# Will this change to a Trainium2 kernel pass its check?

The kernel runs 3 model parts in a row (unet, mamba780, pythia1b) on the 8 cores of one Trainium2 chip. It is written with Tile and Bass and kept as a source tree under src/, which a build step joins into one file. The check builds it, runs it in the instruction-level simulator with the race detector on, and compares the outputs with a reference. The source before the change passes.

## The change

~~~diff
--- a/src/common/exchange.py
+++ b/src/common/exchange.py
@@ -8,10 +8,12 @@
     return k.pool.remote_dma_broadcast_einops(dst, src, remote_sem=arrived, local_sem=local, rearrange=pattern)
 def arrival(k, n, piece):
     return k.sem(f"ag{n % 2}{piece}")
+def sent(k, n):
+    return k.sem(f"agl{n % 2}"), PIECES * (n // 2 + 1)
 def gather160(k, n, buf, wide, fold, cut, sem, value):
     width = wide.shape[1]
     js = width // 128
-    local = k.sem(f"agl{n}")
+    local = k.sem(f"agl{n % 2}")
     def straight(piece, a, b):
         to_all(k, buf[:, 0:8, a:b], wide[:, a:b], "R p t -> S p R t", arrival(k, n, piece), local)
     k.pool.wait_ge(sem, value - 1)
--- a/src/pythia/output.py
+++ b/src/pythia/output.py
@@ -1,4 +1,4 @@
-from src.common.exchange import deal, to_all
+from src.common.exchange import deal, to_rank0
 from src.common.kernel import ALU
 from src.common.stream import issue_by, loaded
 from src.pythia.config import TOK, UP
@@ -37,7 +37,7 @@
     for g in GROUPS:
         deal(k, s["rv"][:, g], s["po"][32 * g : 32 * g + TOK, :], "R (S a) c -> S (R a) c", k.sem("po.r"), k.sem("mg.l"))
 def rows(k, bank):
-    s, pe, v, p = k.sb, k.pe, k.dve, k.pool
+    s, pe, v, n = k.sb, k.pe, k.dve, TOK // 8
     pe.wait_ge(k.sem("po.r"), 64)
     pe.wait_ge(k.sem("w.b"), 32)
     for lhs, rhs in ((s["pick"][0:TOK, 80:112], lambda g: s["rv"][:, g]), (s["ones_bf"][0:2, 0:32], lambda g: s["pbias"][:, 512 * g : 512 * g + 512])):
@@ -47,7 +47,10 @@
     mm.then_inc(k.sem("po.pe"), 1)
     v.wait_ge(k.sem("po.pe"), 2)
     v.tensor_copy(s["y2s"][:], bank[:]).then_inc(k.sem("po.dv"), 1)
-    p.wait_ge(k.sem("po.dv"), 4)
-    for g in GROUPS:
-        to_all(k, s["y2row"][:, 512 * g : 512 * g + 512], s["y2s"][32 * g : 32 * g + TOK // 8, :], "R a c -> S (R a) c", k.sem("po.y"), k.sem("mg.l"))
+    def moves(r):
+        return [(s["y2row"][n * r : n * r + n, 512 * g : 512 * g + 512], s["y2s"][32 * g : 32 * g + n, :]) for g in GROUPS]
+    for eng in (k.pool, k.act):
+        eng.wait_ge(k.sem("po.dv"), 4)
+    issue_by(k.act, k.sem("po.own"), moves(0))
+    to_rank0(k, moves, "po.y")
 
--- a/src/schedule.py
+++ b/src/schedule.py
@@ -1,6 +1,6 @@
 from concourse import mybir
 from src.common import arena, stream
-from src.common.exchange import GAIN, PIECES, arrival, on_rank0_wait, sends_done
+from src.common.exchange import GAIN, arrival, on_rank0_wait, sends_done, sent
 from src.common.kernel import BF
 from src.common.warm import warm
 from src.common.tables import EXP, GELU, SILU, SQRT, load_table
@@ -10,7 +10,7 @@
 from src.unet.config import TAPS
 def after_sends(k, n, *engs):
     for eng in engs:
-        eng.wait_ge(k.sem(f"agl{n}"), PIECES)
+        eng.wait_ge(*sent(k, n))
 def after_gather(k, n, *engs):
     for eng in engs:
         eng.wait_ge(arrival(k, n, "B"), 16 * (n // 2 + 1))
@@ -200,12 +200,13 @@
     rows.stored(k, 1)
     p_output.rows(k, b[0])
     rows.stored(k, 2)
-    k.pool.wait_ge(k.sem("po.y"), 64)
-    for n in range(5):
-        k.pool.wait_ge(k.sem(f"agl{n}"), PIECES)
-    k.pool.wait_ge(k.sem("mg.l"), 16 * 16)
+    k.pool.wait_ge(k.sem("po.own"), 64)
+    on_rank0_wait(k, "po.y", GAIN, "y2.ok")
+    for n in (3, 4):
+        k.pool.wait_ge(*sent(k, n))
+    k.pool.wait_ge(k.sem("mg.l"), 16 * 12)
     k.pool.wait_ge(k.sem("mr.l"), 16 * 3)
-    sends_done(k, 4)
+    sends_done(k, 5)
 def store(k, out, dram):
     with k.tc.If(k.rank(k.sp) == 0):
         k.nc.sync.dma_start(out=out, in_=dram)
@@ -218,7 +219,7 @@
     y1 = [k.nc.dram_tensor(f"y1_rows{j}", [128, 1536], BF) for j in range(3)]
     with arena.section(k, "unet"):
         unet_layer(k)
-    with arena.section(k, "mamba", [("y0.ok", [y0]), *((f"y1.{j}", [y1[j]]) for j in range(3))]):
+    with arena.section(k, "mamba", [("y0.ok", [y0]), *((f"y1.{j}", [y1[j]]) for j in range(3)), ("y2.ok", [])]):
         mamba_stream(k, y0)
         mamba_layer(k, y0)
         pythia_layer(k, y1)
--- a/src/unet/attention.py
+++ b/src/unet/attention.py
@@ -1,4 +1,4 @@
-from src.common.exchange import PIECES
+from src.common.exchange import sent
 from src.common.kernel import ACT, ALU, AXIS
 from src.common.tables import EXP_LN, load_table
 from src.unet import qkv
@@ -102,7 +102,7 @@
     a.activation(s[rec][:], s[rec][:], ACT.Exp, scale=-1.0).then_inc(ln, 1)
     v.wait_ge(ln, 2 + 2 * i)
     if i == 0:
-        v.wait_ge(k.sem("agl2"), PIECES)
+        v.wait_ge(*sent(k, 2))
     v.tensor_tensor(s[h][:], mixed, s[rec][:], ALU.mult).then_inc(k.sem("un.h"), 1)
 def run(k, act_gap):
     load_table(k, EXP_LN)
--- a/src/unet/conv.py
+++ b/src/unet/conv.py
@@ -1,4 +1,4 @@
-from src.common.exchange import PIECES, arrival, gather160
+from src.common.exchange import arrival, gather160, sent
 from src.common.groupnorm import DVE_STEPS, combine, moments, moments_both
 from src.common.kernel import ACT, ALU, BF
 from src.common.stream import loaded
@@ -33,7 +33,7 @@
 def activate(k, n, src0, src1, func):
     s, a, h = k.sb, k.act, k.sem("un.h")
     if n:
-        a.wait_ge(k.sem(f"agl{n - 1}"), PIECES)
+        a.wait_ge(*sent(k, n - 1))
     a.wait_ge(k.sem("gn.dv"), DVE_STEPS * n + 19)
     a.activation(s["h0"][:], src0, func, bias=s["gn_bi"][:, 0:1], scale=s["gn_sc"][:, 0:1]).then_inc(h, 1)
     a.wait_ge(k.sem("gn.dv"), DVE_STEPS * n + 20)
~~~

## Review

The change merges the local send semaphores agl by parity and replaces the last all-core broadcast by sends to rank 0. What does src/common/exchange.py define for to_rank0, sends_done, on_rank0_wait, PIECES and GAIN?

~~~text
$ cat -n src/common/exchange.py | sed -n '1,80p'
1	from concourse.bass import Dst, RemoteDMATransfer
2	from concourse.replica_groups import get_cc_xor_peer_info
3	from src.common.kernel import CORES
4	PIECES = 64
5	def to_all(k, dst, src, pattern, arrived, local, **sizes):
6	    return k.pool.remote_dma_broadcast_einops(dst, src, remote_sem=arrived, local_sem=local, repeat=pattern, sizes=sizes or None)
7	def deal(k, dst, src, pattern, arrived, local):
8	    return k.pool.remote_dma_broadcast_einops(dst, src, remote_sem=arrived, local_sem=local, rearrange=pattern)
9	def arrival(k, n, piece):
10	    return k.sem(f"ag{n % 2}{piece}")
11	def gather160(k, n, buf, wide, fold, cut, sem, value):
12	    width = wide.shape[1]
13	    js = width // 128
14	    local = k.sem(f"agl{n}")
15	    def straight(piece, a, b):
16	        to_all(k, buf[:, 0:8, a:b], wide[:, a:b], "R p t -> S p R t", arrival(k, n, piece), local)
17	    k.pool.wait_ge(sem, value - 1)
18	    straight("A", 0, cut)
19	    k.pool.wait_ge(sem, value)
20	    for h in range(2):
21	        to_all(k, buf[:, 8 + h, 0:width], fold[h : 32 * js : 2, :], "R (j c) t -> S (R c) (j t)", arrival(k, n, "F"), local, j=js)
22	    straight("B", cut, width)
23	def engines(rank):
24	    mask = get_cc_xor_peer_info(rank, rank).peer_dma_mask
25	    return [e for e in range(16) if mask >> e & 1]
26	GAIN = sum(len(engines(r)) for r in range(1, CORES))
27	def to_rank0(k, moves, sem):
28	    for arm in k.pool.switch_core_id(n=128):
29	        r = arm.logical % CORES
30	        if r == 0:
31	            k.pool.nop()
32	            continue
33	        peer = get_cc_xor_peer_info(arm.logical, r)
34	        assert peer.peer_dma_mask == sum(1 << e for e in engines(r))
35	        pieces = [([src], [Dst(dst, rid=peer.peer_routing_id, pnc=peer.peer_pid, write_sem=k.sem(sem))]) for dst, src in moves(r)]
36	        k.pool.remote_dma_fused([RemoteDMATransfer(dma_engine_mask=peer.peer_dma_mask, pieces=pieces)], local_sem=k.sem("p2p"))
37	def on_rank0_wait(k, sem, value, ready):
38	    for arm in k.pool.switch_core_id(n=128):
39	        if arm.logical % CORES == 0:
40	            k.pool.wait_ge(k.sem(sem), value)
41	        else:
42	            k.pool.nop()
43	    k.pool.nop().then_inc(k.sem(ready), 1)
44	def sends_done(k, calls):
45	    for arm in k.pool.switch_core_id(n=128):
46	        r = arm.logical % CORES
47	        if r:
48	            k.pool.wait_ge(k.sem("p2p"), calls * len(engines(r)))
49	        else:
50	            k.pool.nop()
~~~

exchange.py shows that a gather issues four broadcasts on one local semaphore, that to_rank0 builds one fused transfer from moves(r) for each rank but 0, which only gets a nop, and that GAIN sums engine counts over ranks 1 to 7. Which lines of src/ use to_rank0, on_rank0_wait, sends_done, GAIN, p2p, issue_by or gather160?

~~~text
$ grep -rnE 'to_rank0|on_rank0_wait|sends_done|GAIN|p2p|issue_by|gather160|agl|PIECES' src
src/mamba/rows.py:1:from src.common.exchange import GAIN, deal, on_rank0_wait, to_rank0
src/mamba/rows.py:76:    to_rank0(k, moves, f"mo.rows{j}")
src/mamba/rows.py:79:    on_rank0_wait(k, f"mo.rows{j}", GAIN, f"y1.{j}")
src/pythia/output.py:3:from src.common.stream import issue_by, loaded
src/pythia/output.py:12:    issue_by(k.sp, k.sem("w.b"), [(k.sb["pbias"][i : i + 1, :], k.ins[f"pythia1b_{x}"].unsqueeze(0)) for i, x in enumerate(("b_o", "b_down"))])
src/schedule.py:3:from src.common.exchange import GAIN, PIECES, arrival, on_rank0_wait, sends_done
src/schedule.py:13:        eng.wait_ge(k.sem(f"agl{n}"), PIECES)
src/schedule.py:32:    stream.issue_by(k.pool, k.sem("w.qkv"), pythia.attention(k, "q", 0, 8))
src/schedule.py:37:    stream.issue_by(k.act, k.sem("w.v"), unet.value(k))
src/schedule.py:38:    stream.issue_by(k.act, k.sem("w.o"), unet.out(k))
src/schedule.py:42:    stream.issue_by(k.pool, k.sem("w.qkv"), pythia.attention(k, "q", 8, 16))
src/schedule.py:48:    stream.issue_by(k.pool, k.sem("w.dt"), mamba.dt_loads(k))
src/schedule.py:49:    stream.issue_by(k.pool, k.sem("w.qkv"), pythia.attention(k, "v", 0, 8))
src/schedule.py:98:    stream.issue_by(k.pool, k.sem("w.qkv"), pythia.attention(k, "k", 0, 16) + pythia.attention(k, "v", 8, 16))
src/schedule.py:176:    on_rank0_wait(k, "un.rows", GAIN, "y0.ok")
src/schedule.py:205:        k.pool.wait_ge(k.sem(f"agl{n}"), PIECES)
src/schedule.py:208:    sends_done(k, 4)
src/common/stream.py:14:def issue_by(eng, sem, parts):
src/common/exchange.py:4:PIECES = 64
src/common/exchange.py:11:def gather160(k, n, buf, wide, fold, cut, sem, value):
src/common/exchange.py:14:    local = k.sem(f"agl{n}")
src/common/exchange.py:26:GAIN = sum(len(engines(r)) for r in range(1, CORES))
src/common/exchange.py:27:def to_rank0(k, moves, sem):
src/common/exchange.py:36:        k.pool.remote_dma_fused([RemoteDMATransfer(dma_engine_mask=peer.peer_dma_mask, pieces=pieces)], local_sem=k.sem("p2p"))
src/common/exchange.py:37:def on_rank0_wait(k, sem, value, ready):
src/common/exchange.py:44:def sends_done(k, calls):
src/common/exchange.py:48:            k.pool.wait_ge(k.sem("p2p"), calls * len(engines(r)))
src/unet/output.py:1:from src.common.exchange import gather160, to_rank0
src/unet/output.py:15:    gather160(k, 4, s["yT"], s["x0"][:, 0:384], s["x1"], CUT, y, 2)
src/unet/output.py:31:    to_rank0(k, lambda r: [(rows_view(dram)[:, :, MINE * r : MINE * r + MINE], k.sb["xt"][:])], "un.rows")
src/unet/conv.py:1:from src.common.exchange import PIECES, arrival, gather160
src/unet/conv.py:36:        a.wait_ge(k.sem(f"agl{n - 1}"), PIECES)
src/unet/conv.py:42:    gather160(k, n, k.sb[buf], k.sb["h0"][:], k.sb["h1"], CUT, k.sem("un.h"), 2 * n + 2)
src/unet/attention.py:1:from src.common.exchange import PIECES
src/unet/attention.py:105:        v.wait_ge(k.sem("agl2"), PIECES)
src/unet/load.py:3:from src.common.stream import issue_by
src/unet/load.py:20:    issue_by(k.act, k.sem("w.c1"), taps(k, 1, TAPS[2:])[0])
~~~

exchange.py also shows that on_rank0_wait increments its ready semaphore once on every core after the branch. What is the order of waits and sections in src/schedule.py around the end of the kernel?

~~~text
$ cat -n src/schedule.py | sed -n '150,229p'
150	def pythia_layer(k, y1):
151	    b = k.ps
152	    k.sp.wait_ge(k.sem("mo.xp"), 1)
153	    k.sp.wait_ge(k.sem("mg.r24"), 64)
154	    stream.issue(k, pythia.L_PO, pythia.out(k) + pythia.down(k, 0) + pythia.down(k, 1))
155	    m_output.sum24(k, b[6])
156	    rows.partial_send(k, 0)
157	    rows.partial_pe(k, 5, b[1], (k.sem("mg.t"), 3))
158	    rows.copy(k, 5, b[1])
159	    rows.partial_send(k, 1)
160	    p_norm.mean(k, b[6][:, 312:336])
161	    rows.partial_pe(k, 6, b[2], (k.sem("mg.t"), 4))
162	    rows.copy(k, 6, b[2])
163	    p_norm.variance(k, b[6][:, 336:360])
164	    load_table(k, EXP)
165	    rows.partial_pe(k, 7, b[7], rows.copied(k, 0))
166	    rows.partial_pe(k, 8, b[5], rows.copied(k, 1))
167	    p_norm.affine(k, 0, "ha")
168	    p_norm.affine(k, 1, "hm")
169	    p_output.begin(k)
170	    k.pe.wait_ge(*rows.copied(k, 2))
171	    for i, out in enumerate((b[4][:, 0:48], b[4][:, 48:96], b[6][:, 0:48])):
172	        p_qkv.project(k, i, out)
173	    rows.copy(k, 7, b[7])
174	    rows.copy(k, 8, b[5])
175	    rows.partial_send(k, 2)
176	    on_rank0_wait(k, "un.rows", GAIN, "y0.ok")
177	    k.pe.wait_ge(*rows.copied(k, 3))
178	    p_qkv.finish(k, b[4][:, 0:96], b[6][:, 0:48], b[0])
179	    k.pe.wait_ge(*rows.copied(k, 5))
180	    p_attention.scores(k, b[3], b[1])
181	    p_attention.softmax(k, b[1])
182	    rows.squares_scale(k)
183	    ffn.up(k, b[0], range(0, 4))
184	    k.pe.wait_ge(k.sem("pq.dv"), 3)
185	    p_attention.turn(k, b[3], b[4])
186	    p_attention.mix(k, b[6])
187	    ffn.up(k, b[0], range(4, 8))
188	    load_table(k, GELU)
189	    ffn.gelu(k, b[0])
190	    for j, bank in ((0, b[2]), (1, b[7])):
191	        rows.finish(k, j, bank, rows.copied(k, 8))
192	        rows.send(k, y1[j], j)
193	    p_output.partial(k, b[1])
194	    p_output.send(k, b[1])
195	def last_rows(k, y1):
196	    b = k.ps
197	    rows.finish(k, 2, b[5])
198	    rows.send(k, y1[2], 2)
199	    rows.stored(k, 0)
200	    rows.stored(k, 1)
201	    p_output.rows(k, b[0])
202	    rows.stored(k, 2)
203	    k.pool.wait_ge(k.sem("po.y"), 64)
204	    for n in range(5):
205	        k.pool.wait_ge(k.sem(f"agl{n}"), PIECES)
206	    k.pool.wait_ge(k.sem("mg.l"), 16 * 16)
207	    k.pool.wait_ge(k.sem("mr.l"), 16 * 3)
208	    sends_done(k, 4)
209	def store(k, out, dram):
210	    with k.tc.If(k.rank(k.sp) == 0):
211	        k.nc.sync.dma_start(out=out, in_=dram)
212	def run(k):
213	    arena.place(k, unet.PLAN)
214	    arena.place(k, mamba.PLAN)
215	    arena.place(k, pythia.PLAN)
216	    arena.banks(k)
217	    y0 = k.nc.dram_tensor("y0_rows", [512, 1280], BF)
218	    y1 = [k.nc.dram_tensor(f"y1_rows{j}", [128, 1536], BF) for j in range(3)]
219	    with arena.section(k, "unet"):
220	        unet_layer(k)
221	    with arena.section(k, "mamba", [("y0.ok", [y0]), *((f"y1.{j}", [y1[j]]) for j in range(3))]):
222	        mamba_stream(k, y0)
223	        mamba_layer(k, y0)
224	        pythia_layer(k, y1)
225	        last_rows(k, y1)
226	        p_output.biases(k)
227	        k.sp.wait_ge(*stream.loaded(k, pythia.L_DN1))
228	    with k.tc.manual_schedule(engines={mybir.EngineType.SP}):
229	        for half in (slice(0, 640), slice(640, 1280)):
~~~

The grep shows agl in schedule.py lines 13 and 205, conv.py 36 and attention.py 105, and p2p in exchange.py alone; the section takes a list of ready names and DRAM tensors. How does the end of run store y2?

~~~text
$ cat -n src/schedule.py | sed -n '226,260p'
226	        p_output.biases(k)
227	        k.sp.wait_ge(*stream.loaded(k, pythia.L_DN1))
228	    with k.tc.manual_schedule(engines={mybir.EngineType.SP}):
229	        for half in (slice(0, 640), slice(640, 1280)):
230	            store(k, k.outs[0][:, half], y0[:, half])
231	        for j, i in enumerate(rows.BLOCKS):
232	            store(k, k.outs[1][128 * i : 128 * i + 128], y1[j][:, :])
233	        k.nc.sync.dma_start(out=k.outs[2], in_=k.sb["y2row"][:])
~~~

The order at the end of the kernel is rows.stored 0 and 1, p_output.rows, rows.stored 2, then the final waits. What do the full bodies of src/pythia/output.py say about y2s, y2row and biases?

~~~text
$ cat -n src/pythia/output.py | sed -n '1,60p'
1	from src.common.exchange import deal, to_all
2	from src.common.kernel import ALU
3	from src.common.stream import issue_by, loaded
4	from src.pythia.config import TOK, UP
5	from src.pythia.plan import L_DN0, L_DN1, L_PO
6	GROUPS = range(4)
7	def begin(k):
8	    k.dve.tensor_scalar(k.sb["eye8"][:], k.sb["eye"][:], 0.125, None, ALU.mult).then_inc(k.sem("po.dv"), 1)
9	    k.dve.memset(k.sb["mixT"][:, :, TOK:32], 0.0).then_inc(k.sem("po.dv"), 1)
10	def biases(k):
11	    k.sp.wait_ge(k.sem("pf.pe"), 1)
12	    issue_by(k.sp, k.sem("w.b"), [(k.sb["pbias"][i : i + 1, :], k.ins[f"pythia1b_{x}"].unsqueeze(0)) for i, x in enumerate(("b_o", "b_down"))])
13	def partial(k, bank):
14	    s, pe = k.sb, k.pe
15	    def add(g, lhs, rhs, a, b, start=False, stop=False):
16	        n = lhs.shape[1]
17	        return pe.matmul(bank[32 * g : 32 * g + n, a:b], lhs, rhs, start=start, stop=stop, skip_group_check=True, tile_position=(0, 32 * g))
18	    for wait in ((k.sem("po.dv"), 2), (k.sem("pn.ac"), 1), loaded(k, L_PO), (k.sem("pa.dv"), 11)):
19	        pe.wait_ge(*wait)
20	    for m in range(2):
21	        for g in GROUPS:
22	            add(g, s["mixT"][:, m], s["pwo"][:, m, 512 * g : 512 * g + 512], 0, 512, start=(m == 0))
23	    for i in range(4):
24	        for g in GROUPS:
25	            add(g, s["xT"][:, 4 * g + i], s["eye8"][:], 128 * i, 128 * i + 128)
26	    for wait in (loaded(k, L_DN0), loaded(k, L_DN1), (k.sem("pf.ac"), 1)):
27	        pe.wait_ge(*wait)
28	    for j in range(UP):
29	        for g in GROUPS:
30	            mm = add(g, s["hid"][:, j], s["wdown"][:, j, 512 * g : 512 * g + 512], 0, 512, stop=(j == UP - 1))
31	    mm.then_inc(k.sem("po.pe"), 1)
32	def send(k, bank):
33	    s, v, p, dv = k.sb, k.dve, k.pool, k.sem("po.dv")
34	    v.wait_ge(k.sem("po.pe"), 1)
35	    v.tensor_copy(s["po"][:], bank[:]).then_inc(dv, 1)
36	    p.wait_ge(dv, 3)
37	    for g in GROUPS:
38	        deal(k, s["rv"][:, g], s["po"][32 * g : 32 * g + TOK, :], "R (S a) c -> S (R a) c", k.sem("po.r"), k.sem("mg.l"))
39	def rows(k, bank):
40	    s, pe, v, p = k.sb, k.pe, k.dve, k.pool
41	    pe.wait_ge(k.sem("po.r"), 64)
42	    pe.wait_ge(k.sem("w.b"), 32)
43	    for lhs, rhs in ((s["pick"][0:TOK, 80:112], lambda g: s["rv"][:, g]), (s["ones_bf"][0:2, 0:32], lambda g: s["pbias"][:, 512 * g : 512 * g + 512])):
44	        for g in GROUPS:
45	            mm = pe.matmul(bank[32 * g : 32 * g + 32, :], lhs, rhs(g), start=(lhs.shape[0] == TOK), stop=(lhs.shape[0] == 2), skip_group_check=True,
46	                           tile_position=(0, 32 * g))
47	    mm.then_inc(k.sem("po.pe"), 1)
48	    v.wait_ge(k.sem("po.pe"), 2)
49	    v.tensor_copy(s["y2s"][:], bank[:]).then_inc(k.sem("po.dv"), 1)
50	    p.wait_ge(k.sem("po.dv"), 4)
51	    for g in GROUPS:
52	        to_all(k, s["y2row"][:, 512 * g : 512 * g + 512], s["y2s"][32 * g : 32 * g + TOK // 8, :], "R a c -> S (R a) c", k.sem("po.y"), k.sem("mg.l"))
~~~

The change creates po.own and y2.ok and keeps po.y and mg.l in other amounts. Which lines of src/ name y2row, y2s, po.y, mg.l, y2.ok or section?

~~~text
$ grep -rnE 'y2row|y2s|po\.y|mg\.l|\.ok|section|po\.dv|po\.own' src
src/mamba/output.py:38:    here, sent = k.sem("mg.r24"), k.sem("mg.l")
src/mamba/rows.py:10:    deal(k, s["rx"][:, :, 0:1280], s["xt"][:, 0:3], "R (S a) i c -> S a i (R c)", k.sem("mr.x"), k.sem("mg.l"))
src/mamba/rows.py:28:        deal(k, k.sb["ssr"][32 * n : 32 * n + ROWS], k.sb["ssq"][:], "R (S a) i -> S a R i", k.sem("mr.s"), k.sem("mg.l"))
src/pythia/output.py:8:    k.dve.tensor_scalar(k.sb["eye8"][:], k.sb["eye"][:], 0.125, None, ALU.mult).then_inc(k.sem("po.dv"), 1)
src/pythia/output.py:9:    k.dve.memset(k.sb["mixT"][:, :, TOK:32], 0.0).then_inc(k.sem("po.dv"), 1)
src/pythia/output.py:18:    for wait in ((k.sem("po.dv"), 2), (k.sem("pn.ac"), 1), loaded(k, L_PO), (k.sem("pa.dv"), 11)):
src/pythia/output.py:33:    s, v, p, dv = k.sb, k.dve, k.pool, k.sem("po.dv")
src/pythia/output.py:38:        deal(k, s["rv"][:, g], s["po"][32 * g : 32 * g + TOK, :], "R (S a) c -> S (R a) c", k.sem("po.r"), k.sem("mg.l"))
src/pythia/output.py:49:    v.tensor_copy(s["y2s"][:], bank[:]).then_inc(k.sem("po.dv"), 1)
src/pythia/output.py:50:    p.wait_ge(k.sem("po.dv"), 4)
src/pythia/output.py:52:        to_all(k, s["y2row"][:, 512 * g : 512 * g + 512], s["y2s"][32 * g : 32 * g + TOK // 8, :], "R a c -> S (R a) c", k.sem("po.y"), k.sem("mg.l"))
src/pythia/plan.py:12:PLAN += pack("UA", 1280, [("y2row", (TOK, 2048), BF)])
src/pythia/plan.py:19:PLAN += pack("MA", 0, [("rv", (TOK, 4, 512), BF), ("po", (P, 512), BF), ("y2s", (P, 512), BF), ("smx", (TOK, 4), F32)])
src/schedule.py:176:    on_rank0_wait(k, "un.rows", GAIN, "y0.ok")
src/schedule.py:203:    k.pool.wait_ge(k.sem("po.y"), 64)
src/schedule.py:206:    k.pool.wait_ge(k.sem("mg.l"), 16 * 16)
src/schedule.py:219:    with arena.section(k, "unet"):
src/schedule.py:221:    with arena.section(k, "mamba", [("y0.ok", [y0]), *((f"y1.{j}", [y1[j]]) for j in range(3))]):
src/schedule.py:233:        k.nc.sync.dma_start(out=k.outs[2], in_=k.sb["y2row"][:])
src/common/arena.py:27:def section(k, name, ready=(), engines=("pe", "act", "dve", "pool", "sp")):
~~~

Open hazards: the GAIN and p2p counts with four pieces, parity-shared agl waits, and the unconditional read of y2row on ranks 1 to 7 whose other rows may lack a write. What do the moves and waits of src/mamba/rows.py look like, and how many pieces does each transfer there carry?

~~~text
$ cat -n src/mamba/rows.py | sed -n '1,80p'
1	from src.common.exchange import GAIN, deal, on_rank0_wait, to_rank0
2	from src.common.kernel import ALU, AXIS
3	from src.common.roots import by_pool
4	from src.mamba.config import CH, EPS, INNER, ROWS
5	BLOCKS = (2, 1, 0)
6	WHO = "ddadaaaaa"
7	def residual(k):
8	    s, p = k.sb, k.pool
9	    p.wait_ge(k.sem("un.y"), 4)
10	    deal(k, s["rx"][:, :, 0:1280], s["xt"][:, 0:3], "R (S a) i c -> S a i (R c)", k.sem("mr.x"), k.sem("mg.l"))
11	def repeat(k):
12	    k.pool.wait_ge(k.sem("mr.x"), 16)
13	    k.pool.tensor_copy(k.sb["rx"][:, :, 1280:CH], k.sb["rx"][:, :, 0:256]).then_inc(k.sem("mr.dup"), 1)
14	def spread(k, j, bank, *waits):
15	    s, i = k.sb, BLOCKS[j]
16	    for wait in ((k.sem("mr.dup"), 1), *waits):
17	        k.pe.wait_ge(*wait)
18	    for n in range(3):
19	        mm = k.pe.matmul(bank[32 * n : 32 * n + 32, :], s["eye_bf"][0:ROWS, 0:32], s["rx"][:, i, 512 * n : 512 * n + 512], tile_position=(0, 32 * n))
20	    mm.then_inc(k.sem("mr.sp"), 1)
21	    k.act.wait_ge(k.sem("mr.sp"), j + 1)
22	    k.act.copy(s["rxs"][:, i], bank[0:96, :]).then_inc(k.sem("mr.rx"), 1)
23	def squares_begin(k):
24	    k.pool.memset(k.sb["ssr"][:], 1.0)
25	def squares_send(k):
26	    k.pool.wait_ge(k.sem("mg.sq"), 3)
27	    for n in range(3):
28	        deal(k, k.sb["ssr"][32 * n : 32 * n + ROWS], k.sb["ssq"][:], "R (S a) i -> S a R i", k.sem("mr.s"), k.sem("mg.l"))
29	def squares_scale(k):
30	    v, dv, rs = k.dve, k.sem("mr.dv"), k.sb["rs"][:]
31	    v.wait_ge(k.sem("mr.s"), 48)
32	    v.tensor_reduce(rs, k.sb["ssr"][:].rearrange("p r i -> p i r"), AXIS.X, ALU.add).then_inc(dv, 1)
33	    v.wait_ge(dv, 1)
34	    v.tensor_scalar(rs, rs, 1.0 / INNER, EPS, ALU.mult, ALU.add).then_inc(dv, 1)
35	    k.pool.wait_ge(dv, 2)
36	    by_pool(k, rs).then_inc(k.sem("mr.pool"), 1)
37	def copied(k, x):
38	    return k.sem(f"mr.e{WHO[x]}"), WHO[: x + 1].count(WHO[x])
39	def partial_pe(k, x, bank, *waits):
40	    s, pe, i, n = k.sb, k.pe, BLOCKS[x // 3], x % 3
41	    for wait in ((k.sem("mg.t"), 2 + x // 3), *waits):
42	        pe.wait_ge(*wait)
43	    for m in range(3):
44	        mm = pe.matmul(bank[:], s["gT"][:, m, 128 * i : 128 * i + 128], s["wor"][:, m, 512 * n : 512 * n + 512], start=(m == 0), stop=(m == 2))
45	    mm.then_inc(k.sem("mr.pe"), 1)
46	def copy(k, x, bank):
47	    j, n = x // 3, x % 3
48	    eng = {"a": k.act, "d": k.dve}[WHO[x]]
49	    dst = (k.sb["pb"][:, j] if j < 2 else k.sb["pb2"][:])[:, 512 * n : 512 * n + 512]
50	    eng.wait_ge(k.sem("mr.pe"), x + 1)
51	    (eng.copy if WHO[x] == "a" else eng.tensor_copy)(dst, bank[:]).then_inc(copied(k, x)[0], 1)
52	def partial_send(k, j):
53	    k.pool.wait_ge(k.sem("mg.r24"), 64)
54	    for x in range(3 * j, 3 * j + 3):
55	        k.pool.wait_ge(*copied(k, x))
56	    src = k.sb["pb"][:, j] if j < 2 else k.sb["pb2"][:]
57	    deal(k, k.sb["rb"][:, BLOCKS[j]], src, "R (S a) c -> S (R a) c", k.sem(f"mr.r{j}"), k.sem("mr.l"))
58	def finish(k, j, bank, *waits):
59	    s, pe, v, i = k.sb, k.pe, k.dve, BLOCKS[j]
60	    for wait in ((k.sem(f"mr.r{j}"), 16), *waits):
61	        pe.wait_ge(*wait)
62	    for n in range(3):
63	        mm = pe.matmul(bank[32 * n : 32 * n + 32, :], s["pick"][:, 0:32], s["rb"][:, i, 512 * n : 512 * n + 512], tile_position=(0, 32 * n))
64	    mm.then_inc(k.sem("mr.fin"), 1)
65	    for wait in ((k.sem("mr.fin"), j + 1), (k.sem("mr.pool"), 1), (k.sem("mr.rx"), 3)):
66	        v.wait_ge(*wait)
67	    v.scalar_tensor_tensor(s["yb"][0:96, i], bank[0:96, :], s["rs"][:, i : i + 1], s["rxs"][:, i], ALU.mult, ALU.add).then_inc(k.sem("mr.y"), 1)
68	def send(k, dram, j):
69	    out = dram.rearrange("(s a) c -> s a c", s=8)
70	    def moves(r):
71	        return [(out[r, :, 512 * n : 512 * n + 512], k.sb["yb"][32 * n : 32 * n + ROWS, BLOCKS[j]]) for n in range(3)]
72	    k.pool.wait_ge(k.sem("mr.y"), j + 1)
73	    k.act.wait_ge(k.sem("mr.y"), j + 1)
74	    for dst, src in moves(0):
75	        k.act.dma_start(out=dst, in_=src).then_inc(k.sem(f"mo.own{j}"), 16)
76	    to_rank0(k, moves, f"mo.rows{j}")
77	def stored(k, j):
78	    k.pool.wait_ge(k.sem(f"mo.own{j}"), 48)
79	    on_rank0_wait(k, f"mo.rows{j}", GAIN, f"y1.{j}")
~~~

rows.py shows the older sends carry three pieces into DRAM, wait on GAIN, and write the own slice by the Activation queue. Whether an unwritten read is caught is still open. Which lines of the library deal with uninitialised memory in the interpreter or simulator?

~~~text
$ grep -rnE '[Uu]ninit|unwritten|never.written|not been written|\bNaN-fill|poison' lib/concourse
(library or docs, not printed)
~~~

y2row lies in region UA at byte 1280, and its rows 3 to 23 are no longer written on ranks 1 to 7. Which entries of the plans lie in UA or MA, and what is TOK?

~~~text
$ grep -rnE 'pack\("(UA|MA)"|^TOK|TOK =|TOK,.*=' src
src/mamba/plan.py:15:PLAN += pack("MA", 7680, [("rb", (P, 3, CH), BF)])
src/mamba/plan.py:16:PLAN += pack("UA", 6400, [
src/mamba/plan.py:19:PLAN += pack("UA", 19456, [("wcol", (P, 10), BF), ("pick", (P, 112), BF)])
src/mamba/plan.py:20:PLAN += pack("UA", 2560, [("xrow", (LAST, CH), BF), ("xres", (P, 12, LAST), BF)])
src/mamba/plan.py:21:PLAN += pack("MA", 0, [("sq", (P, CHUNKS, 384), BF)])
src/mamba/plan.py:22:PLAN += pack("MA", 0, [("sz", (P, 3, MINE), BF), ("mg", (P, 3, MINE), BF), ("gT", (P, 3, 384), BF), ("sqj", (P, MINE), BF)])
src/mamba/plan.py:23:PLAN += pack("MA", 7680, [("Rb", (P, 384), F32), ("uS", (P, 5, 392), BF), ("valT", (P, 3, 384), BF), ("putT", (P, 384), BF), ("getT", (P, 384), BF)])
src/mamba/plan.py:24:PLAN += pack("MA", 16992, [
src/mamba/plan.py:31:PLAN += pack("MA", 16992, [("rxs", (96, 3, 512), BF)])
src/pythia/config.py:1:TOK, CH, PAST, HEAD, FF = 24, 2048, 128, 256, 8192
src/pythia/plan.py:7:PLAN += pack("MA", 0, [("kp", (P, TOK, HEAD), BF)])
src/pythia/plan.py:12:PLAN += pack("UA", 1280, [("y2row", (TOK, 2048), BF)])
src/pythia/plan.py:13:PLAN += pack("UA", 6400, [
src/pythia/plan.py:19:PLAN += pack("MA", 0, [("rv", (TOK, 4, 512), BF), ("po", (P, 512), BF), ("y2s", (P, 512), BF), ("smx", (TOK, 4), F32)])
src/pythia/attention.py:19:        pe.matmul(bank[0:TOK, PAST : PAST + 1], s["prod"][:, m], s["ones_f"][:, 0:1], start=(m == 0), stop=(m == 1))
src/pythia/attention.py:25:    v.tensor_reduce(mx[:, 0:1], bank[0:TOK, 0 : PAST + 1], AXIS.X, ALU.max, negate=True).then_inc(dv, 1)
src/pythia/attention.py:27:    a.activation(s["pe1"][:, 0 : PAST + 1], bank[0:TOK, 0 : PAST + 1], ACT.Exp, bias=mx[:, 0:1], accum_out=mx[:, 1:2]).then_inc(k.sem("pa.ac"), 1)
~~~

TOK is 24, so each rank owns three rows, and y2row takes UA bytes 1280 to 5376, and xrow begins inside that span, at 2560. What does lib/concourse/timeline_sim.py say it checks on reads?

~~~text
$ cat -n lib/concourse/timeline_sim.py | sed -n '160,200p'
(library or docs, not printed)
~~~

In timeline_sim.py the CoreConfig field check_uninitialized_reads defaults to True. xrow at UA byte 2560 shares bytes with y2row, and the parity hazard needs the order of gathers and waits. How do lines 9 to 88 of src/schedule.py order after_sends and the gathers?

~~~text
$ cat -n src/schedule.py | sed -n '9,88p'
9	from src.unet import attention, conv, load, output, plan as unet
10	from src.unet.config import TAPS
11	def after_sends(k, n, *engs):
12	    for eng in engs:
13	        eng.wait_ge(k.sem(f"agl{n}"), PIECES)
14	def after_gather(k, n, *engs):
15	    for eng in engs:
16	        eng.wait_ge(arrival(k, n, "B"), 16 * (n // 2 + 1))
17	def unet_layer(k):
18	    load.dmas(k)
19	    stream.issue(k, unet.L_C1, unet.taps(k, 1, TAPS[:2]))
20	    q, key = unet.query_key(k, "q"), unet.query_key(k, "k")
21	    load.turn(k)
22	    prep.columns_begin(k)
23	    rows.squares_begin(k)
24	    prep.masks(k)
25	    conv.block1(k)
26	    load.late_dmas(k)
27	    after_gather(k, 0, k.act)
28	    prep.dmas(k)
29	    warm(k, 27, k.ps[7])
30	    conv.convolve1(k)
31	    after_gather(k, 0, k.sp, k.pool)
32	    stream.issue_by(k.pool, k.sem("w.qkv"), pythia.attention(k, "q", 0, 8))
33	    stream.issue(k, unet.L_C2, unet.taps(k, 2, TAPS) + q[:1])
34	    conv.block2(k)
35	    after_sends(k, 1, k.sp, k.act)
36	    stream.issue(k, unet.L_K, key[:1] + q[1:] + key[1:])
37	    stream.issue_by(k.act, k.sem("w.v"), unet.value(k))
38	    stream.issue_by(k.act, k.sem("w.o"), unet.out(k))
39	    warm(k, 25, k.ps[0])
40	    conv.convolve2(k)
41	    after_sends(k, 1, k.pool)
42	    stream.issue_by(k.pool, k.sem("w.qkv"), pythia.attention(k, "q", 8, 16))
43	    conv.block3(k)
44	    after_gather(k, 2, k.sp)
45	    first, later = mamba.loads(k)
46	    stream.issue(k, mamba.L_U, first + pythia.early(k) + later)
47	    after_gather(k, 2, k.pool)
48	    stream.issue_by(k.pool, k.sem("w.dt"), mamba.dt_loads(k))
49	    stream.issue_by(k.pool, k.sem("w.qkv"), pythia.attention(k, "v", 0, 8))
50	    prep.columns(k, k.ps[7])
51	    prep.diagonals(k)
52	    warm(k, 24, k.ps[5])
53	    attention.run(k, p_prep.dmas)
54	    conv.send(k, 3, "gB")
55	    k.pe.wait_ge(k.sem("un.h"), 8)
56	    p_prep.keys(k, range(0, 3), (k.ps[4], k.ps[5]), k.ps[7])
57	    prep.gains(k)
58	    warm(k, 3, k.ps[7])
59	    output.project(k)
60	    prep.late_gains(k)
61	    p_prep.columns(k, k.ps[6])
62	    p_prep.keys(k, range(3, 6), (k.ps[0], k.ps[1]), k.ps[7])
63	def mamba_stream(k, y0):
64	    after_gather(k, 4, k.sp)
65	    stream.issue(k, mamba.L_O, mamba.output_loads(k) + pythia.values(k) + pythia.up(k, 0) + pythia.up(k, 1))
66	    output.own_rows(k, y0)
67	def mamba_layer(k, y0):
68	    b = k.ps
69	    k.pe.wait_ge(k.sem("pk.ac"), 6)
70	    output.turn_rows(k)
71	    norm.squares(k)
72	    proj.first(k, (b[3], b[1], b[2]))
73	    proj.dt(k, b[0])
74	    norm.sums(k, b[7])
75	    proj.channels(k, b[4], 128)
76	    decay.steps(k, b[0])
77	    proj.channels(k, b[5], 256)
78	    decay.cumulate(k, b[0])
79	    decay.fades(k, 0, b[7])
80	    norm.spread(k, b[6])
81	    m_conv.pad(k)
82	    decay.fades(k, 1, b[0])
83	    for x in (2, 0, 1, 3, 4):
84	        m_conv.scale(k, x)
85	    decay.fades(k, 2, b[7])
86	    m_conv.taps(k, 0)
87	    decay.fades(k, 3, b[0])
88	    m_conv.taps(k, 1)
~~~

conv.py line 36 waits for agl of n minus 1 and line 42 issues the gather, per the grep. What happens between these, and which engine increments un.h?

~~~text
$ cat -n src/unet/conv.py | sed -n '28,60p'
28	            for q in range(4):
29	                lo, hi = max(128 * q, 1 - j), min(128 * q + 128, POS + 1 - j)
30	                mm = pe.matmul(fold[32 * q : 32 * q + 32, lo - 128 * q : hi - 128 * q], w[:, ch, j, 128:160], g[:, ch, lo + j - 1 : hi + j - 1],
31	                               start=(n + ch == 0), stop=(n == 2 and ch == CHUNKS - 1), tile_position=(0, 32 * q))
32	    mm.then_inc(cv, 1)
33	def activate(k, n, src0, src1, func):
34	    s, a, h = k.sb, k.act, k.sem("un.h")
35	    if n:
36	        a.wait_ge(k.sem(f"agl{n - 1}"), PIECES)
37	    a.wait_ge(k.sem("gn.dv"), DVE_STEPS * n + 19)
38	    a.activation(s["h0"][:], src0, func, bias=s["gn_bi"][:, 0:1], scale=s["gn_sc"][:, 0:1]).then_inc(h, 1)
39	    a.wait_ge(k.sem("gn.dv"), DVE_STEPS * n + 20)
40	    a.activation(s["h1"][:], src1, func, bias=s["gn_bi"][:, 1:2], scale=s["gn_sc"][:, 1:2]).then_inc(h, 1)
41	def send(k, n, buf):
42	    gather160(k, n, k.sb[buf], k.sb["h0"][:], k.sb["h1"], CUT, k.sem("un.h"), 2 * n + 2)
43	def block1(k):
44	    s, vec, v, a = k.sb, k.sb["vec"], k.dve, k.act
45	    wide, fold = k.ps[0][:].bitcast(BF)[:, 0:512], k.ps[1][:].bitcast(BF)[:, 0:128]
46	    v.wait_ge(k.sem("in.pe"), 1)
47	    k.pe.wait_ge(k.sem("in.grp"), 1)
48	    moments_both(k, 0, wide, fold)
49	    load.first_vectors(k)
50	    combine(k, 0, vec[:, G1], vec[:, B1], vec[:, ZERO])
51	    a.wait_ge(k.sem("gn.dv"), 2)
52	    a.copy(s["x0"][:], wide)
53	    a.copy(s["x1"][:], fold)
54	    activate(k, 0, wide, fold, ACT.Silu)
55	    send(k, 0, "gA")
56	def convolve1(k):
57	    ready = [loaded(k, L_C1), loaded(k, L_C1 + 1), (k.sem("w.c1"), 48)]
58	    convolve(k, 0, k.sb["wc1"], ready, k.sb["gA"], k.ps[4], k.ps[5], load.vectors)
59	def block2(k):
60	    vec, v, cv = k.sb["vec"], k.dve, k.sem("un.cv")
~~~

conv.py line 36 makes Activation wait for send n minus 1 before its un.h increments, and Pool waits on un.h ahead of each gather that conv.py line 42 issues; gather 4 in unet/output.py is given another semaphore, y. What remains is that ranks 1 to 7 read rows of y2row that no longer arrive there.

## Verdict

1. The change shares agl semaphores by gather parity, and replaces the y2 broadcasts by sends to rank 0 plus Activation DMAs that write rows 0 to 2 locally.
2. Parity: Where n is not 0, conv.py 36 makes Activation wait for sends n-1 before its own un.h increments, and Pool waits on un.h ahead of each gather that conv.py 42 issues. Gather 2 therefore follows the wait for gather 0. The waits of SP, Activation and Pool on gather 1 (schedule.py 35, 41) likely precede gather 3 through the key loads and attention; the lines between were not all read.
3. Counts: rows.py 71 and 79 already use three pieces with GAIN. mg.l loses 4 broadcasts of 16. sends_done 5 counts un.rows, three mo.rows and po.y.
4. Heaviest: schedule.py 233 stores all 24 rows of y2row without the rank test of line 210. Formerly the broadcast filled them on every core. Now ranks 1 to 7 write three local rows, 0 to 2. Rows 3 to 23 are no longer written there, and y2row shares bytes with xrow from UA 2560. If the run checks that a read finds bytes written through the tensor it reads, that store likely fails.

Forecast: bad read.

## The check

~~~text
tile_stack_unet_mamba780_pythia1b.py: 39 modules, 1891 lines
E   concourse.bass_interp.WorkerFailure: Worker process crashed during simulation: 2 (exit code 1), 3 (exit code 1), 4 (exit code 1), 5 (exit code 1), 6 (exit code 1), 7 (exit code 1), 8 (exit code 1)
E   Worker 2 raised RuntimeError: Attempt to read data for sbuf tensor timed_kernel/y2row_226 (id: 138) accessed memory that's potentially conflicting with
E     - timed_kernel/x0_108 (debug: Some(OpDebugInfo(OpDebugInfoData { op_name: None, tensorizer_id: None, filename: Some("tile_stack_unet_mamba780_pythia1b.py"), lineno: Some(158), bass_funcname: Some("common_arena__place"), kernel_name: Some("test_tile_stack_unet_mamba780_pythia1b:timed_kernel"), 
E     - timed_kernel/x1_109 (debug: Some(OpDebugInfo(OpDebugInfoData { op_name: None, tensorizer_id: None, filename: Some("tile_stack_unet_mamba780_pythia1b.py"), lineno: Some(158), bass_funcname: Some("common_arena__place"), kernel_name: Some("test_tile_stack_unet_mamba780_pythia1b:timed_kernel"), 
E     - timed_kernel/xrow_175 (debug: Some(OpDebugInfo(OpDebugInfoData { op_name: None, tensorizer_id: None, filename: Some("tile_stack_unet_mamba780_pythia1b.py"), lineno: Some(158), bass_funcname: Some("common_arena__place"), kernel_name: Some("test_tile_stack_unet_mamba780_pythia1b:timed_kernel"), 
E    [len(self.mem_ids) = 166]
E   caused by RuntimeError: in instruction I-5903: OpDebugInfo(OpDebugInfoData { op_name: None, tensorizer_id: None, filename: Some("tile_stack_unet_mamba780_pythia1b.py"), lineno: Some(1881), bass_funcname: Some("schedule__run"), kernel_name: Some("test_tile_stack_unet_mamba780_pythia1b:timed_kernel"), 
E   (The other workers' errors are in this exception's `raised`, and on stderr.)
1 failed
~~~

## Finding the cause

The output confirms it: workers 2 to 8, ranks 1 to 7, crash, and the error printed for worker 2 is a read of y2row over x0, x1 and xrow, inside schedule run. What do the changed lines of src/schedule.py look like around the final stores, so that the rank test can be applied to the third output?

~~~text
$ cat -n src/schedule.py | sed -n '195,234p'
195	def last_rows(k, y1):
196	    b = k.ps
197	    rows.finish(k, 2, b[5])
198	    rows.send(k, y1[2], 2)
199	    rows.stored(k, 0)
200	    rows.stored(k, 1)
201	    p_output.rows(k, b[0])
202	    rows.stored(k, 2)
203	    k.pool.wait_ge(k.sem("po.own"), 64)
204	    on_rank0_wait(k, "po.y", GAIN, "y2.ok")
205	    for n in (3, 4):
206	        k.pool.wait_ge(*sent(k, n))
207	    k.pool.wait_ge(k.sem("mg.l"), 16 * 12)
208	    k.pool.wait_ge(k.sem("mr.l"), 16 * 3)
209	    sends_done(k, 5)
210	def store(k, out, dram):
211	    with k.tc.If(k.rank(k.sp) == 0):
212	        k.nc.sync.dma_start(out=out, in_=dram)
213	def run(k):
214	    arena.place(k, unet.PLAN)
215	    arena.place(k, mamba.PLAN)
216	    arena.place(k, pythia.PLAN)
217	    arena.banks(k)
218	    y0 = k.nc.dram_tensor("y0_rows", [512, 1280], BF)
219	    y1 = [k.nc.dram_tensor(f"y1_rows{j}", [128, 1536], BF) for j in range(3)]
220	    with arena.section(k, "unet"):
221	        unet_layer(k)
222	    with arena.section(k, "mamba", [("y0.ok", [y0]), *((f"y1.{j}", [y1[j]]) for j in range(3)), ("y2.ok", [])]):
223	        mamba_stream(k, y0)
224	        mamba_layer(k, y0)
225	        pythia_layer(k, y1)
226	        last_rows(k, y1)
227	        p_output.biases(k)
228	        k.sp.wait_ge(*stream.loaded(k, pythia.L_DN1))
229	    with k.tc.manual_schedule(engines={mybir.EngineType.SP}):
230	        for half in (slice(0, 640), slice(640, 1280)):
231	            store(k, k.outs[0][:, half], y0[:, half])
232	        for j, i in enumerate(rows.BLOCKS):
233	            store(k, k.outs[1][128 * i : 128 * i + 128], y1[j][:, :])
234	        k.nc.sync.dma_start(out=k.outs[2], in_=k.sb["y2row"][:])
~~~

The workers that raised are 2 to 8 and worker 1, which is rank 0, is absent. What else does check.log say of the failing instruction I-5903 and its line?

~~~text
$ grep -rnE 'I-5903|Worker [0-9] raised|potentially conflicting|lineno: Some\(1881\)|Race' check.log
17:RuntimeError: in instruction I-5903: OpDebugInfo(OpDebugInfoData { op_name: None, tensorizer_id: None, filename: Some("tile_stack_unet_mamba780_pythia1b.py"), lineno: Some(1881), bass_funcname: Some("schedule__run"), kernel_name: Some("test_tile_stack_unet_mamba780_pythia1b:timed_k
33:RuntimeError: Attempt to read data for sbuf tensor timed_kernel/y2row_226 (id: 138) accessed memory that's potentially conflicting with
39:RuntimeError: in instruction I-5903: OpDebugInfo(OpDebugInfoData { op_name: None, tensorizer_id: None, filename: Some("tile_stack_unet_mamba780_pythia1b.py"), lineno: Some(1881), bass_funcname: Some("schedule__run"), kernel_name: Some("test_tile_stack_unet_mamba780_pythia1b:timed_k
55:RuntimeError: Attempt to read data for sbuf tensor timed_kernel/y2row_226 (id: 138) accessed memory that's potentially conflicting with
61:RuntimeError: in instruction I-5903: OpDebugInfo(OpDebugInfoData { op_name: None, tensorizer_id: None, filename: Some("tile_stack_unet_mamba780_pythia1b.py"), lineno: Some(1881), bass_funcname: Some("schedule__run"), kernel_name: Some("test_tile_stack_unet_mamba780_pythia1b:timed_k
77:RuntimeError: Attempt to read data for sbuf tensor timed_kernel/y2row_226 (id: 138) accessed memory that's potentially conflicting with
83:RuntimeError: in instruction I-5903: OpDebugInfo(OpDebugInfoData { op_name: None, tensorizer_id: None, filename: Some("tile_stack_unet_mamba780_pythia1b.py"), lineno: Some(1881), bass_funcname: Some("schedule__run"), kernel_name: Some("test_tile_stack_unet_mamba780_pythia1b:timed_k
99:RuntimeError: Attempt to read data for sbuf tensor timed_kernel/y2row_226 (id: 138) accessed memory that's potentially conflicting with
105:RuntimeError: in instruction I-5903: OpDebugInfo(OpDebugInfoData { op_name: None, tensorizer_id: None, filename: Some("tile_stack_unet_mamba780_pythia1b.py"), lineno: Some(1881), bass_funcname: Some("schedule__run"), kernel_name: Some("test_tile_stack_unet_mamba780_pythia1b:timed_
121:RuntimeError: Attempt to read data for sbuf tensor timed_kernel/y2row_226 (id: 138) accessed memory that's potentially conflicting with
127:RuntimeError: in instruction I-5903: OpDebugInfo(OpDebugInfoData { op_name: None, tensorizer_id: None, filename: Some("tile_stack_unet_mamba780_pythia1b.py"), lineno: Some(1881), bass_funcname: Some("schedule__run"), kernel_name: Some("test_tile_stack_unet_mamba780_pythia1b:timed_
143:RuntimeError: Attempt to read data for sbuf tensor timed_kernel/y2row_226 (id: 138) accessed memory that's potentially conflicting with
[cut]
~~~

The printed part of the log repeats the same instruction, I-5903, in schedule run at line 1881 of the joined file, six times before the cut, and line 234 of src/schedule.py is the y2row store without a rank test. Does the check pass once that store goes through the helper store, like the other outputs?

Workers 2 to 8, ranks 1 to 7, crash. The printed log repeats I-5903 in schedule run, and the error printed for worker 2 is a read of y2row that meets bytes last written through x0, x1 and xrow. That read is line 234 of src/schedule.py, which copies all 24 rows of y2row to the third output on every core. Before the change, four broadcasts in pythia/output.py filled y2row on every core. The change sends the three rows of each of ranks 1 to 7 to rank 0 alone with to_rank0, and moves(0) fills only rows 0 to 2 locally. On ranks 1 to 7, rows 3 to 23 therefore keep older tensors' data at those UA bytes. The first two outputs go through store, which tests the rank for 0 at line 211; the third does not. Replacing the broadcast without that test set the error off.

~~~diff
--- a/src/schedule.py
+++ b/src/schedule.py
@@ -231,5 +231,5 @@
             store(k, k.outs[0][:, half], y0[:, half])
         for j, i in enumerate(rows.BLOCKS):
             store(k, k.outs[1][128 * i : 128 * i + 128], y1[j][:, :])
-        k.nc.sync.dma_start(out=k.outs[2], in_=k.sb["y2row"][:])
+        store(k, k.outs[2], k.sb["y2row"][:])
 
~~~

The check likely passes: ranks 1 to 7 skip the y2row read, as they already skip the stores of the other outputs, and rank 0 reads 24 rows that the sends and its own Activation DMA have written. The remaining risk is an unordered pair between that Activation DMA and the sends of x0.

~~~text
tile_stack_unet_mamba780_pythia1b.py: 39 modules, 1891 lines
Relative error of output 0 in the simulator: 2.766e-03
Relative error of output 1 in the simulator: 4.697e-03
Relative error of output 2 in the simulator: 5.557e-03
1 passed
~~~

## Why

The change replaced the four broadcasts in src/pythia/output.py, which filled y2row on every core, with to_rank0 sends into rank 0 and Activation DMAs that write rows 0 to 2 locally on each core. The store of y2row at the end of src/schedule.py still ran on every core. On ranks 1 to 7, rows 3 to 23 therefore had no write through y2row; workers 2 to 8 crashed, and the error printed for worker 2 lists x0, x1 and xrow as potentially conflicting with its read of y2row. Routing that one store through the helper store, which tests for rank 0, made the check pass with the sends unchanged.

In these runs, the store of y2row held where each core executing it had all 24 rows filled, and failed where seven cores executing it had only three.

Read before the verdict: src/common/exchange.py:1-80, src/schedule.py:150-229, src/schedule.py:226-260, src/pythia/output.py:1-60, src/mamba/rows.py:1-80, lib/concourse/timeline_sim.py:160-200, src/schedule.py:9-88, src/unet/conv.py:28-60.
